# Will this change to a Trainium2 kernel pass its check?

The kernel runs 4 model parts in a row (falcon, t5enc, olmo, t5dec) on the 8 cores of one Trainium2 chip. It is written with Tile and Bass and kept as a source tree under src/, which a build step joins into one file. The check builds it, runs it in the instruction-level simulator with the race detector on, and compares the outputs with a reference. The source before the change passes.

## The change

~~~diff
--- a/src/t5dec/config.py
+++ b/src/t5dec/config.py
@@ -25,7 +25,7 @@
 )
 UNITS_B = ("V2 X0", "V3 G0 K4")
 UNITS_C = ("K5", "K6 V4 V5 K7")
-UNITS_X = ("v6 w6", "v7 w7", "", "")
-WARM_MIX2, WARM_U2 = 13, 7
+UNITS_X = ("v6", "w6", "v7", "w7")
+WARM_MIX2 = 10
 DOWN_AHEAD, DOWN_BEHIND = (0, 1, 2), (3, 4, 5, 6, 7)
 
--- a/src/t5dec/cross.py
+++ b/src/t5dec/cross.py
@@ -86,22 +86,21 @@
     ps[1] = cross_scores(st, 1)
     for par in range(2):
         cross_max(st, 1, par, ps[1][par])
+    cross_transpose(st, 0, 0)
+    cross_evacuate(st, 0, 0, 0)
+    cross_transpose(st, 0, 1)
+    cross_evacuate(st, 0, 1, 0)
+    for par in range(2):
         cross_exp(st, 1, par, ps[1][par])
-    cross_transpose(st, 0, 0)
-    cross_evacuate(st, 0, 0)
     units(st, UNITS_X[1])
-    cross_transpose(st, 0, 1)
-    cross_evacuate(st, 0, 1)
+    cross_mix(st, 0, 0)
     units(st, UNITS_X[2])
-    cross_transpose(st, 1, 0)
-    cross_evacuate(st, 1, 0)
-    cross_mix(st, 0, 0)
+    cross_mix(st, 0, 1)
     units(st, UNITS_X[3])
-    cross_mix(st, 0, 1)
-    cross_transpose(st, 1, 1)
-    cross_evacuate(st, 1, 1, 5)
-    cross_mix(st, 1, 0)
     send(0, cross_mixed(st, 0))
-    cross_mix(st, 1, 1)
+    for par in range(2):
+        cross_transpose(st, 1, par)
+        cross_evacuate(st, 1, par)
+        cross_mix(st, 1, par)
     send(1, cross_mixed(st, 1))
 
--- a/src/t5dec/ffn.py
+++ b/src/t5dec/ffn.py
@@ -1,19 +1,19 @@
 from src.common.config import ACTF, ALU, F32, KD, P
-from src.t5dec.config import T
+from src.t5dec.config import T, half
 def ffn_banks(st):
     for n in range(5):
         st.t[f"ffps{n}"] = st.bank("ff", [P, 2, T], n=n)
     st.t["ffup4"] = st.bank("ff_up", [P, T])
 def ffn_part(st, n, which):
     return st.t["ffup4"][:] if (n, which) == (4, 1) else st.t[f"ffps{n}"][:, which, :]
-def ffn_matmuls(st, n, u_all, slots):
+def ffn_matmuls(st, n, u_all, a):
     for which, name in enumerate(("wg", "wu")):
-        for k in slots:
+        for k in range(KD):
             w = st.t[f"{name}{k // 4}"][:].rearrange("p k (q n) -> p k n q", n=5)
-            first = k == 0 and (which == 0 or n == 4)
-            last = k == KD - 1 and (which == 1 or n == 4)
-            u = u_all[:, 8 * (k % 2) + k // 2, :]
-            st.sum(ffn_part(st, n, which), [(w[:, k % 4, n, :], u)], start=first, stop=last)
+            first = (a, k) == (0, 0) and (which == 0 or n == 4)
+            last = (a, k) == (1, KD - 1) and (which == 1 or n == 4)
+            pair = (w[:, k % 4, n, :], u_all[:, a, k, :])
+            st.sum(ffn_part(st, n, which)[:, half(a)], [pair], start=first, stop=last, skip_group_check=True)
 def ffn_hidden(st, n, rsb):
     nc = st.nc
     gs, gl, us = (st.tile(f"{name}{n}", [P, T], F32) for name in ("gs", "gl", "us"))
--- a/src/t5dec/plan.py
+++ b/src/t5dec/plan.py
@@ -17,7 +17,7 @@
 BANKS = dict(
     g_a=5, hT=(4, 5), qsT=2, rsb1=5, ksT=3, ss=(2, 3), vs=1, ss_r=4, ss_p=5, ss_m=4,
     v=0, xs=5, g_c=5, g_m=4, o=(2, 3), o_row=4,
-    qc=(2, 3), rs2=1, cs=((4, 6), (2, 4)), cs_p=((1, 6), (1, 2)), cs_m=(7, 3), cs_x=(0, 6), co=(2, 4), co_row=5,
+    qc=(2, 3), rs2=1, cs=((4, 6), (2, 4)), cs_p=((1, 6), (1, 2)), cs_m=(7, 3), cs_x=(0, 6), co=(2, 3), co_row=5,
     x2n=(0, 1), ff=(2, 4, 5, 6, 7), ff_up=3, rs3=0, rsb3=1, down=(0, 1),
 )
 UNIT_BANKS = (0, 1)
--- a/src/t5dec/project.py
+++ b/src/t5dec/project.py
@@ -1,6 +1,6 @@
 from src.common.config import ACTF, ALU, F32, P
 from src.common.norms import token_squares
-from src.t5dec.config import T
+from src.t5dec.config import HALF, T, half
 def gained_residual(st, name, res, gain):
     out = st.tile(name, [P, 2, T], F32)
     for m in range(2):
@@ -24,6 +24,19 @@
         nc.vector.tensor_tensor(out=xT[:, m, :], in0=ps[m][:], in1=res[:, m, :], op=ALU.add)
         nc.scalar.activation(out=sq[:, m, :], in_=xT[:, m, :], func=ACTF.Square)
     return xT, sq
+def project_half(st, a, weight, x, res, resg, gain):
+    nc, tokens = st.nc, half(a)
+    cols = st.t[weight][:].rearrange("p k (q m) -> p k m q", m=2)
+    ps, u = st.bank("co", [P, 2, HALF], n=a), st.tile(f"co_u{a}", [P, 2, HALF])
+    st.project(lambda m: ps[:, m, :], lambda k, m: cols[:, k, m, :], x)
+    for m in range(2):
+        nc.vector.scalar_tensor_tensor(
+            out=u[:, m, :], in0=ps[:, m, :], scalar=gain[:, m : m + 1], in1=resg[:, m, tokens], op0=ALU.mult, op1=ALU.add
+        )
+    xT = st.t["co_x"][:, :, tokens]
+    nc.vector.tensor_tensor(out=xT, in0=ps[:], in1=res[:, :, tokens], op=ALU.add)
+    nc.scalar.activation(out=st.t["co_sq"][:, :, tokens], in_=xT, func=ACTF.Square)
+    return u
 def square_row(st, name, sq):
     n = sq.shape[2]
     ps = st.bank(f"{name}_row", [1, n])
--- a/src/t5dec/stages.py
+++ b/src/t5dec/stages.py
@@ -6,13 +6,13 @@
 from src.common.program import Layer
 from src.common.stream import SMALL
 from src.t5dec.config import (
-    DOWN_AHEAD, DOWN_BEHIND, HALF, KF, RT, S, T, UNITS_B, UNITS_C, UNITS_OLMO, WARM_MIX2, WARM_U2, half,
+    DOWN_AHEAD, DOWN_BEHIND, HALF, KF, RT, S, T, UNITS_B, UNITS_C, UNITS_OLMO, WARM_MIX2,
 )
 from src.t5dec.cross import cross_attention
 from src.t5dec.ffn import down_matmuls, ffn_banks, ffn_hidden, ffn_matmuls
 from src.t5dec.memory import OWN_TILES, share_tiles, units
 from src.t5dec.plan import UNIT_BANKS, ffn, first_loads, mem, plan, square, w_down
-from src.t5dec.project import gained_residual, project_residual, residual_by_token, square_row
+from src.t5dec.project import gained_residual, project_half, project_residual, residual_by_token, square_row
 from src.t5dec.selfatt import (
     act_copy, broadcast_tokens, dve_scaled, self_mix, self_probT, self_qk, self_scores, self_softmax, self_v,
     token_inv_rms, x_scales, x_squares, x_transposed,
@@ -42,15 +42,14 @@
 def load_behind_x(st):
     st.stream.load(square(st, "wv") + square(st, "wo") + square(st, "wcq"), gate=st.prog.next_x.rows)
 def landing_zones(st):
-    names = ("mix1_all", "u1_all", "u2_all")
-    st.mix1_all, st.u1_all, st.u2_all = (st.tile(name, [P, KD, T]) for name in names)
-    st.mix2_all = st.tile("mix2_all", [P, 2, KD, HALF])
+    st.mix1_all, st.u1_all = (st.tile(name, [P, KD, T]) for name in ("mix1_all", "u1_all"))
+    st.mix2_all, st.u2_all = (st.tile(name, [P, 2, KD, HALF]) for name in ("mix2_all", "u2_all"))
     st.rows1, st.rows2 = (st.tile(name, [N_CORES, T], F32) for name in ("rows1", "rows2"))
     st.arriving = [st.mix1_all, st.u1_all, st.rows1, st.mix2_all, st.u2_all, st.rows2]
     st.ex.land(*st.arriving)
     st.ex.reuse("own0", "own1", "y0", "y1", "own_y", "part0", "part03")
 def flat(t):
-    return t[:].rearrange("p k t -> p (k t)")
+    return t[:].rearrange("p k t -> p (k t)") if len(t.shape) == 3 else t[:]
 def eight_slots(t, n):
     return flat(t)[:, 1024 * n : 1024 * n + 1024]
 def self_attention(st, last_fold, last_sums, last_scales, last_rows):
@@ -93,18 +92,19 @@
     units(st, UNITS_C[1])
     st.ex.settle("shared")
 def cross(st):
-    cross_attention(st, st.u1_all, st.rows1, lambda a, mix2: st.ex.exchange(
-        f"mix2{a}", st.mix2_all[:, a].rearrange("p k t -> p (k t)"), flat(mix2), SPREAD, group="sends"
-    ))
+    def send(name, land, a, src):
+        st.ex.exchange(f"{name}{a}", flat(land[:, a]), flat(src), SPREAD, group="sends")
+    cross_attention(st, st.u1_all, st.rows1, lambda a, mix2: send("mix2", st.mix2_all, a, mix2))
     st.ex.reuse("mem0", "mem1")
-    st.keep_warm(WARM_MIX2, 3)
-    send_u2 = lambda m, u: st.ex.exchange(f"u2{m}", eight_slots(st.u2_all, m), u[:, m, :], SPREAD, group="sends")
-    parts = [(half(a), lambda k, a=a: st.mix2_all[:, a, k, :]) for a in range(2)]
-    x2, sq2 = project_residual(st, "co", "wco", parts, st.x1, st.x1g, st.t["g_m"], send_u2)
+    x2, sq2 = st.tile("co_x", [P, 2, T], F32), st.tile("co_sq", [P, 2, T])
+    for a in range(2):
+        mixed = lambda k, a=a: st.mix2_all[:, a, k, :]
+        send("u2", st.u2_all, a, project_half(st, a, "wco", mixed, st.x1, st.x1g, st.t["g_m"]))
+        if a == 0:
+            st.keep_warm(WARM_MIX2, 5)
     st.ex.exchange("q2", st.rows2[:], square_row(st, "co", sq2)[:], ROWS, group="sends")
     st.x2n = residual_by_token(st, x2)
     st.stream.load(w_down(st, DOWN_BEHIND), after=st.copied, desc=SMALL)
-    st.keep_warm(WARM_U2, 3)
 def feed_forward(st, stores):
     st.hid_all = st.tile("hid_all", [P, KF, T])
     st.outg = st.tile("outg", [P, N_CORES, CW])
@@ -112,17 +112,13 @@
     st.ex.reuse("part1", "self", "u1", "q1", "mix20", "mix21")
     st.ex.land(st.hid_all, st.outg)
     ffn_banks(st)
-    even, odd = list(range(0, KD, 2)), list(range(1, KD, 2))
-    ffn_matmuls(st, 0, st.u2_all, even)
-    ffn_matmuls(st, 1, st.u2_all, even)
+    for n in range(5):
+        ffn_matmuls(st, n, st.u2_all, 0)
     rs3 = token_inv_rms(st, "rs3", st.rows2)
-    ffn_matmuls(st, 0, st.u2_all, odd)
-    rsb = broadcast_tokens(st, "rsb3", rs3)
     for n in range(5):
-        if n == 1:
-            ffn_matmuls(st, n, st.u2_all, odd)
-        elif n > 1:
-            ffn_matmuls(st, n, st.u2_all, even + odd)
+        ffn_matmuls(st, n, st.u2_all, 1)
+        if n == 0:
+            rsb = broadcast_tokens(st, "rsb3", rs3)
         hid = ffn_hidden(st, n, rsb)
         st.ex.exchange(f"h{n}", eight_slots(st.hid_all, n), hid[:], SPREAD, group="sends")
     dps = [st.bank("down", [P, P], n=h) for h in range(2)]
~~~

## Review

The diff reorders transposes, evacuations, mixes and units in src/t5dec/cross.py and moves co to banks 2 and 3. Which banks, tiles and fourth argument do cross_transpose, cross_evacuate, cross_mix and cross_mixed use in that file?

~~~text
$ cat -n src/t5dec/cross.py | sed -n '1,80p'
1	from src.common.attention import exponents, keys_first, over_sums
2	from src.common.config import ALU, BF16, F32, N_CORES, P, block
3	from src.common.norms import inv_rms
4	from src.common.pe import split_copy
5	from src.t5dec.config import EPS, HALF, HD, S, UNITS_X, half
6	from src.t5dec.memory import units
7	def cross_q(st, a, u_all):
8	    ps = st.bank("qc", [P, 2, HALF], n=a)
9	    st.project(lambda m: ps[:, m, :], lambda k, m: st.t["wcq"][:, k, block(m)], lambda k: u_all[:, k, half(a)])
10	    q = st.tile(f"qcT{a}", [P, 2, HALF])
11	    st.nc.scalar.copy(q[:], ps[:])
12	def cross_scale(st, rows8):
13	    ps = st.bank("rs2", [P, 2])
14	    for pair in range(2):
15	        for a in range(2):
16	            out = ps[HALF * pair : HALF * pair + HALF, a : a + 1]
17	            st.sum(out, [(rows8[:, half(a)], st.const.onesf[0:N_CORES, 0:1])], start=a == 0, stop=a == 1)
18	    rs = inv_rms(st, "rs2", ps[:], EPS, 2)
19	    for name, factor in (("scale2", 0.125), ("scale2n", -0.125)):
20	        scale = st.tile(name, [P, 2], F32)
21	        st.nc.vector.tensor_scalar(out=scale[:], in0=rs[:], scalar1=factor, scalar2=None, op0=ALU.mult)
22	def cross_scores(st, a):
23	    ps = [st.bank("cs", [P, S], n=(a, par)) for par in range(2)]
24	    for chunk in range(2):
25	        cols = slice(512 * chunk, 512 * chunk + 512)
26	        for pair in range(2):
27	            for par in range(2):
28	                rows = slice(HD * par, HD * par + HD)
29	                out = ps[par][HALF * pair : HALF * pair + HALF, cols]
30	                st.sum(out, [(st.t[f"qcT{a}"][rows, pair, :], st.t["kT"][rows, pair, cols])])
31	    return ps
32	def cross_max(st, a, par, ps):
33	    col = slice(2 * a + par, 2 * a + par + 1)
34	    junk = st.t["hT"][:].rearrange("p k t -> p (k t)")[:, 0:S]
35	    st.nc.vector.tensor_scalar(
36	        out=junk, in0=ps[:], scalar1=st.t["scale2n"][:, a : a + 1], scalar2=3.0e38, op0=ALU.mult, op1=ALU.min,
37	        accum_out=st.t["cs_bias"][:, col],
38	    )
39	def cross_exp(st, a, par, ps):
40	    col = slice(2 * a + par, 2 * a + par + 1)
41	    prob = st.tile(f"cs_p{2 * a + par}", [P, S])
42	    scale, bias = st.t["scale2"][:, a : a + 1], st.t["cs_bias"][:, col]
43	    exponents(st.nc, prob[:], ps[:], scale, bias=bias, accum_out=st.t["cs_sum"][:, col])
44	def cross_transpose(st, a, par):
45	    prob = st.t[f"cs_p{2 * a + par}"]
46	    ps = st.t[f"cs_pps{a}{par}"] = st.bank("cs_p", [P, 8, P], BF16, n=(a, par))
47	    keys_first(st.nc, ps[:], prob, st.const.ident[:])
48	def cross_evacuate(st, a, par, dve=8):
49	    ps = st.t[f"cs_pps{a}{par}"]
50	    pT = st.tile(f"cs_pT{2 * a + par}", [P, 8, P])
51	    split_copy(st.nc, pT, ps, dve)
52	def cross_mix(st, a, par):
53	    if par == 0:
54	        st.t[f"cs_mps{a}"] = st.bank("cs_m", [P, 2, HD], n=a)
55	    pT, mps = st.t[f"cs_pT{2 * a + par}"], st.t[f"cs_mps{a}"]
56	    for rt in range(8):
57	        for pair in range(2):
58	            rows, h = slice(HALF * pair, HALF * pair + HALF), 2 * pair + par
59	            one = (pT[:, rt, rows], st.t["v"][:, rt, HD * h : HD * h + HD])
60	            st.sum(mps[rows, par, :], [one], start=par == 0 and rt == 0, stop=par == 1 and rt == 7)
61	def cross_mixed(st, a):
62	    nc = st.nc
63	    sums, mps = st.t["cs_sum"][:, 2 * a : 2 * a + 2], st.t[f"cs_mps{a}"]
64	    mixed = st.tile(f"cs_mixed{a}", [P, 2, HD])
65	    over_sums(nc, mixed[:], mps[:], sums, st.tile(f"cs_rinv{a}", [P, 2], F32)[:], 2, HD)
66	    ps = st.bank("cs_x", [P, 2, HALF], n=a)
67	    cols = mixed[:].rearrange("p r e -> p (r e)").rearrange("p (c m) -> p m c", m=2)
68	    for pair in range(2):
69	        rows = slice(HALF * pair, HALF * pair + HALF)
70	        for m in range(2):
71	            st.sum(ps[rows, m, :], [(cols[:, m, :], st.const.ident[:, rows])], start=m == 0, stop=m == 1)
72	    out = st.tile(f"cs_mix{a}", [P, 2, HALF])
73	    nc.vector.tensor_copy(out=out[:], in_=ps[:])
74	    return out
75	def cross_attention(st, u_all, rows8, send):
76	    for name in ("bias", "sum"):
77	        st.tile(f"cs_{name}", [P, 4], F32)
78	    cross_q(st, 0, u_all)
79	    cross_scale(st, rows8)
80	    ps = {0: cross_scores(st, 0)}
~~~

The lines showed transposes on cs_p (1 and 6, then 1 and 2), mixes on cs_m, cross_mixed on cs_x, and dve=8 by default in cross_evacuate. How does src/t5dec/plan.py, whose BANKS line the diff edits, place the SBUF tiles u2_all, co_u, co_x, co_sq, cs_pT and cs_p?

~~~text
$ cat -n src/t5dec/plan.py | sed -n '1,75p'
1	from src.common.arena import Plan
2	from src.common.config import CW, D, KB, KD, P
3	from src.common.stream import by_rows, one_row
4	from src.t5dec.config import FL, RT
5	SBUF = {
6	    **{f"{name}{n}": 76 + 4 * n for n in range(4) for name in ("mem", "memT")},
7	    **{f"memT{n}": 4 * n - 16 for n in range(4, RT)},
8	    "wck": 56, "wcv": 64, "kT": 72, "v": 176,
9	    "wq": 152, "wv": 160, "wk": 168, "wo": 195, "wcq": 180, "g_a_row": 16, "g_c_row": 203, "g_m_row": 203.5,
10	    "x_squares": 52, "mix1_all": 136, "u1_all": 144, "u2_all": 140, "mix2_all": 188, "outg": 176, "hid_all": 56,
11	    "wco": 92, "wg0": 100, "wu0": 105, "wg1": 110, "wu1": 115,
12	    "wg2": 160, "wu2": 165, "wg3": 170, "wu3": 152,
13	    **{f"wd{n}": at for n, at in enumerate((20, 22.5, 25, 27.5, 120, 157, 0, 2.5))},
14	    **{f"cs_p{n}": 76 + 2 * n for n in range(4)}, **{f"cs_pT{n}": 84 + 2 * n for n in range(4)},
15	    **{f"{name}{n}": 180 + 0.5 * (3 * n + i) for n in range(5) for i, name in enumerate(("gs", "gl", "us"))},
16	}
17	BANKS = dict(
18	    g_a=5, hT=(4, 5), qsT=2, rsb1=5, ksT=3, ss=(2, 3), vs=1, ss_r=4, ss_p=5, ss_m=4,
19	    v=0, xs=5, g_c=5, g_m=4, o=(2, 3), o_row=4,
20	    qc=(2, 3), rs2=1, cs=((4, 6), (2, 4)), cs_p=((1, 6), (1, 2)), cs_m=(7, 3), cs_x=(0, 6), co=(2, 4), co_row=5,
21	    x2n=(0, 1), ff=(2, 4, 5, 6, 7), ff_up=3, rs3=0, rsb3=1, down=(0, 1),
22	)
23	UNIT_BANKS = (0, 1)
24	def plan():
25	    fixed = {name: int(at * KB) for name, at in SBUF.items()}
26	    small = [(124, 128), (148, 152), (192.125, 195), (204, 204.875), (30, 52)]
27	    return Plan(fixed, [(int(lo * KB), int(hi * KB)) for lo, hi in small], BANKS)
28	def square(st, name):
29	    return [st.filled(name, [P, KD, CW], by_rows(st.ins[name[0] + "_" + name[1:]]))]
30	def row(st, name, width):
31	    return [st.filled(f"{name}_row", [1, width], one_row(st.ins[name]))]
32	def mem(st, n):
33	    return [st.filled(f"mem{n}", [P, D], st.ins["mem"][P * n : P * n + P, :])]
34	def first_loads(st):
35	    return row(st, "g_a", D) + row(st, "g_c", CW) + row(st, "g_m", CW)
36	def ffn(st, n):
37	    slots = lambda src: by_rows(st.ins[src])[:, 4 * n : 4 * n + 4, :]
38	    return [st.filled(f"{name}{n}", [P, 4, FL], slots(src)) for name, src in (("wg", "w_gate"), ("wu", "w_up"))]
39	def w_down(st, parts):
40	    src = by_rows(st.ins["w_down"])
41	    return [st.filled(f"wd{n}", [P, 5, CW], src[:, 5 * n : 5 * n + 5, :]) for n in parts]
~~~

plan.py put cs_p0 to cs_p3 from 76, cs_pT0 to cs_pT3 from 84, mem and memT0 to memT3 on 76 plus 4n, memT4 to memT7 from 0; co_u, co_x and co_sq have no fixed place. Which banks and tiles do units such as v6, w6, v7 and w7 use in src/t5dec/memory.py, now split over four UNITS_X places?

~~~text
$ cat -n src/t5dec/memory.py | sed -n '1,75p'
1	from src.common.config import BF16, CW, KD, P, block
2	from src.common.order import run
3	from src.common.pe import split_copy, turn_slots
4	from src.common.routes import to_sibling
5	from src.t5dec.config import RT
6	from src.t5dec.selfatt import gains, own_x_columns
7	OWN_TILES = RT // 2
8	def transpose_mem(st, n, *at):
9	    banks = [st.prog.arena.bank(f"mem{n}_b{bank}", bank, [P, 8, P], BF16) for bank in at]
10	    turn_slots(st.nc, banks, st.t[f"mem{n}"][:], st.const.ident[:])
11	    memT = st.tile(f"memT{n}", [P, KD, P])
12	    for part, ps in enumerate(banks):
13	        split_copy(st.nc, memT[:, block(part, 8), :], ps, 5)
14	def share_tiles(st):
15	    st.ex.land(*(st.tile(f"memT{n}", [P, KD, P]) for n in range(OWN_TILES, RT)))
16	    ends = lambda n, q: (st.t[f"memT{m}"][:, block(q, KD // 4), :] for m in (n, OWN_TILES + n))
17	    moves = [(f"mem{n // 2}", *ends(n, q)) for n in range(OWN_TILES) for q in range(4)]
18	    st.ex.send(to_sibling(moves), "shared", forget=True)
19	    for n in range(OWN_TILES // 2):
20	        st.ex.arrive(f"mem{n}")
21	def mem_slot(st, j, k):
22	    return st.t[f"memT{j}"][:, k, :]
23	def unit_bank(st, name, shape, at):
24	    return st.prog.arena.bank(f"{name}_b{at[0]}", at[0], shape) if at else st.unit_banks.next(shape, name=name)
25	def k_unit(st, j, *at):
26	    ps = unit_bank(st, f"kps{j}", [P, 2, P], at)
27	    for part in range(2):
28	        for ct in range(2):
29	            st.project(
30	                lambda m: ps[:, m, :], lambda k, m: st.t["wck"][:, k, block(m)], lambda k: mem_slot(st, j, k), ms=[ct],
31	                ks=range(8 * part, 8 * part + 8), start=(part, ct) == (0, 0), stop=(part, ct) == (1, 1),
32	            )
33	    st.copies.append(st.nc.scalar.copy(st.t["kT"][:, :, P * j : P * j + P], ps[:]))
34	def v_unit(st, j, *at, parts=(0, 1), evacuate=None):
35	    if parts == (0, 1):
36	        st.t[f"vps{j}"] = unit_bank(st, f"vps{j}", [P, CW], at)
37	    elif 0 in parts:
38	        st.t[f"vps{j}"] = st.bank("v", [P, CW])
39	    ps = st.t[f"vps{j}"]
40	    slots = range(0 if 0 in parts else KD // 2, KD if 1 in parts else KD // 2)
41	    st.sum(ps[:], ((mem_slot(st, j, k), st.t["wcv"][:, k, :]) for k in slots), start=0 in parts, stop=1 in parts)
42	    if 1 in parts:
43	        out = st.t["v"][:, j, :]
44	        st.copies.append(st.nc.vector.tensor_copy(out, ps[:]) if evacuate == "dve" else st.nc.scalar.copy(out, ps[:]))
45	def units(st, order):
46	    st.copies = []
47	    def small_gains(_):
48	        gains(st, "g_c", [P, 2], "o (q k) -> o k q")
49	        gains(st, "g_m", [P, 2], "o (q k) -> o k q")
50	    run(order, {
51	        "T": lambda j, *at: transpose_mem(st, j, *at),
52	        "K": lambda j, *at: k_unit(st, j, *at),
53	        "V": lambda j, *at: v_unit(st, j, *at),
54	        "v": lambda j: v_unit(st, j, parts=(0,), evacuate="dve"),
55	        "w": lambda j: v_unit(st, j, parts=(1,), evacuate="dve"),
56	        "A": lambda _: gains(st, "g_a", [P, KD], "o (p k) -> o k p"),
57	        "X": lambda _: own_x_columns(st),
58	        "G": small_gains,
59	    })
60	    return st.copies
~~~

memory.py showed v on the v bank, and w6 or w7 copying into column j of tile v; cross_mix reads columns 0 to 7. Where do units of UNITS_X[0] to UNITS_X[3] stand in cross_attention around the hunk, so that w7 comes before or after cross_mix of (0, 0) in the changed order?

~~~text
$ cat -n src/t5dec/cross.py | sed -n '78,107p'
78	    cross_q(st, 0, u_all)
79	    cross_scale(st, rows8)
80	    ps = {0: cross_scores(st, 0)}
81	    cross_q(st, 1, u_all)
82	    for par in range(2):
83	        cross_max(st, 0, par, ps[0][par])
84	        cross_exp(st, 0, par, ps[0][par])
85	    units(st, UNITS_X[0])
86	    ps[1] = cross_scores(st, 1)
87	    for par in range(2):
88	        cross_max(st, 1, par, ps[1][par])
89	        cross_exp(st, 1, par, ps[1][par])
90	    cross_transpose(st, 0, 0)
91	    cross_evacuate(st, 0, 0)
92	    units(st, UNITS_X[1])
93	    cross_transpose(st, 0, 1)
94	    cross_evacuate(st, 0, 1)
95	    units(st, UNITS_X[2])
96	    cross_transpose(st, 1, 0)
97	    cross_evacuate(st, 1, 0)
98	    cross_mix(st, 0, 0)
99	    units(st, UNITS_X[3])
100	    cross_mix(st, 0, 1)
101	    cross_transpose(st, 1, 1)
102	    cross_evacuate(st, 1, 1, 5)
103	    cross_mix(st, 1, 0)
104	    send(0, cross_mixed(st, 0))
105	    cross_mix(st, 1, 1)
106	    send(1, cross_mixed(st, 1))
~~~

The lines showed UNITS_X[1] ahead of the hunk's first mix; after the change it is w6, so mixes (0, 0) and (0, 1) come before w7 fills v column 7. The hunk also passes dve=0. Where are split_copy and the unit runner defined, and who else names tile v?

~~~text
$ grep -rnE 'def split_copy|def keys_first|st\.t\["v"\]|"v"[:,]|tile\("v"|class Arena|def bank|def tile|def sum\(|def run\(|skip_group_check|def filled' src
src/main.py:9:def tile_stack_falcon_t5_olmo_t5dec_kernel(tc, ins, outs):
src/common/arena.py:39:class Arena:
src/common/arena.py:42:    def tile(self, plan, name, shape, dtype=BF16, key=None, plus=0, bufs=1):
src/common/arena.py:47:    def bank(self, name, index, shape, dtype=F32):
src/common/order.py:25:def run(script, steps):
src/common/attention.py:13:def keys_first(nc, ps, probs, ident):
src/common/pe.py:24:        nc.tensor.matmul(out, in_, ident, start=start and n == 0, stop=stop, skip_group_check=True)
src/common/pe.py:30:def split_copy(nc, out, ps, first):
src/common/program.py:38:    def tile(self, name, shape, dtype=BF16, **how):
src/common/program.py:41:    def tiles(self, name, count, shape, dtype=BF16, **how):
src/common/program.py:43:    def filled(self, name, shape, src, out=None, **how):
src/common/program.py:46:    def filled_parts(self, name, count, shape, src, key=None):
src/common/program.py:49:    def bank(self, name, shape, dtype=F32, n=()):
src/common/program.py:55:    def banks(self, order):
src/common/planner.py:54:    def run(self):
src/common/planner.py:108:        def run():
src/t5dec/stages.py:24:    def sum(self, out, pairs, **how):
src/t5dec/stages.py:32:    st.tile("v", [P, RT, CW])
src/t5dec/cross.py:59:            one = (pT[:, rt, rows], st.t["v"][:, rt, HD * h : HD * h + HD])
src/t5dec/plan.py:8:    "wck": 56, "wcv": 64, "kT": 72, "v": 176,
src/t5dec/memory.py:38:        st.t[f"vps{j}"] = st.bank("v", [P, CW])
src/t5dec/memory.py:43:        out = st.t["v"][:, j, :]
src/t5dec/memory.py:54:        "v": lambda j: v_unit(st, j, parts=(0,), evacuate="dve"),
src/olmo/stages.py:61:    v = s.vps = [s.bank("v", [P, CW], n=i) for i in range(NT)]
src/olmo/attention.py:27:        open_masked(s.nc, ps[:, i * P :], s.const.causal[:, 0, :], s.const.ident[:], skip_group_check=True)
src/olmo/attention.py:31:        accumulate(s.nc, s.sc[i][h][:], [pair], start=False, skip_group_check=True)
src/olmo/ffn.py:11:    return accumulate(s.nc, s.gu[m][:, j, cols], [pair], start=start, stop=k == KD - 1, skip_group_check=True)
src/olmo/spreads.py:25:        accumulate(nc, ps[:, i, :, :], pairs, start=i == 0, skip_group_check=True)
src/falcon/qkv.py:10:    k.v = k.tile("v", [P, NB, HC, DH + 1])
src/falcon/qkv.py:32:                project_T(nc, lambda f: t[:, f, :size], weight, rhs, [f], ks, start=start, stop=stop, skip_group_check=True)
src/falcon/qkv.py:88:            if name == "v":
src/t5enc/plan.py:94:    e.v, e.ssqcol, e.colf = t("v", [NT, HEADS, DH + 1]), e.tiles("ssqcol", 2, [P, 32]), t("colf", [32], F32)
src/t5enc/ffn.py:63:    accumulate(nc, bank[:, lo:hi], pairs, start=False, then=forget, skip_group_check=True)
~~~

The grep placed split_copy at src/common/pe.py:30, v's tile call at src/t5dec/stages.py:32 and the two uses of v in cross.py:59 and memory.py:43. How does src/common/arena.py turn a fixed place and a bank into tiles, and how does a new tile wait for what lay in those bytes?

~~~text
$ cat -n src/common/arena.py | sed -n '1,65p'
1	from concourse import mybir
2	from src.common.config import BF16, F32, KB, P
3	SBUF_BYTES = 212_480
4	BANK, BANKS = 2048, 8
5	CONST_AT = 209_792
6	X_AT = {"t5enc": 32 * KB, "olmo": 140 * KB, "olmo own": 31 * KB, "t5dec": 128 * KB}
7	def size_of(shape, dtype):
8	    size = mybir.dt.size(dtype)
9	    for n in shape[1:]:
10	        size *= n
11	    return -(-size // 32) * 32
12	class Plan:
13	    def __init__(self, fixed, small, banks=()):
14	        self.fixed, self.free, self.placed = fixed, [list(stretch) for stretch in small], {}
15	        self.banks = dict(banks)
16	        self.asked = set()
17	    def check(self):
18	        entries = {*self.fixed, *(("bank", name) for name in self.banks)}
19	        assert self.asked >= entries, entries - self.asked
20	    def leave(self, n):
21	        self.free[n][0] = self.free[n][1]
22	    def place(self, key, size):
23	        self.asked.add(key)
24	        if key in self.fixed:
25	            return self.fixed[key]
26	        if key not in self.placed:
27	            stretch = next((s for s in self.free if s[0] + size <= s[1]), None)
28	            assert stretch, f"no {size} bytes left for {key}: {self.free}"
29	            self.placed[key] = stretch[0]
30	            stretch[0] += size
31	        return self.placed[key]
32	class Banks:
33	    def __init__(self, arena, order):
34	        self.arena, self.order, self.turn = arena, list(order), 0
35	    def next(self, shape, dtype=F32, name="turn"):
36	        index = self.order[self.turn % len(self.order)]
37	        self.turn += 1
38	        return self.arena.bank(f"{name}_b{index}", index, shape, dtype)
39	class Arena:
40	    def __init__(self, sbuf, psum):
41	        self.sbuf, self.psum = sbuf, psum
42	    def tile(self, plan, name, shape, dtype=BF16, key=None, plus=0, bufs=1):
43	        size = size_of(shape, dtype)
44	        at = plan.place(key or name, size * bufs) + plus
45	        assert shape[0] <= P and at + size * bufs <= SBUF_BYTES, (name, at, size)
46	        return self.sbuf.tile(list(shape), dtype, name=name, offset=at, bufs=bufs)
47	    def bank(self, name, index, shape, dtype=F32):
48	        assert index * BANK + size_of(shape, dtype) <= BANKS * BANK, (name, index)
49	        return self.psum.tile(list(shape), dtype, name=name, offset=BANK * index)
~~~

arena.py showed offsets passed straight to SBUF and PSUM tile calls, with growth in free stretches asserted; those lines hold no wait for prior owners. How does the library treat a read of bytes of a live tile that no instruction has written before?

~~~text
$ grep -rnE '[Uu]ninit|[Uu]nwritten|never written|before (it was |being )?writ|not (been )?written|[Ss]tale|poison' lib/concourse
(library or docs, not printed)
~~~

The library list named a poison file of 0xFF bytes (owned_host_bytes_rust.pyi:28) and did not settle the treatment of an unwritten column. Do docs say what Tile's build or the simulator does with a read that no write precedes in the program order?

~~~text
$ grep -rnE '[Uu]ninit|[Uu]nwritten|never (been )?written|bad read|last writer|0xFF|NaN|before .{0,25}(write|written)|belongs to|no writer' docs
(library or docs, not printed)
~~~

The docs lines, among them PSUM group and foreign-bytes checks (docs/trainium-docs/memories/02-psum.md:169-170), did not settle a read of an SBUF column with no earlier write. Do the library's stubs or simulator name a check on such reads, on another tensor's bytes, or on readers without a writer?

~~~text
$ grep -rnE 'last wrote|potentially conflicting|no (prior|earlier|previous) (write|writer)|without a (prior |previous )?writ|reads? .{0,40}(never|nothing|nobody).{0,20}wr|hold.{0,30}another tensor|[Rr]ead.before.write|undefined (data|read|bytes)' lib/concourse
(library or docs, not printed)
~~~

Those two hits, tile_autobufs.py:3865 and dve_uop.py:553, did not show any check on such reads; that point stays open. The hunk passes 0 as the dve count to cross_evacuate, which cross.py:48-51 gives to split_copy. Does src/common/pe.py emit a copy of zero slots, which the build could reject?

~~~text
$ cat -n src/common/pe.py | sed -n '14,45p'
14	    return last
15	def keep_warm(nc, n, ps, zeros, width=512, **how):
16	    how = {"start": True, "stop": True, **how}
17	    for _ in range(n):
18	        nc.tensor.matmul(ps, zeros[:, 0:P], zeros[:, 0:width], **how)
19	def transposes(nc, pairs, ident):
20	    for out, in_ in pairs:
21	        nc.tensor.transpose(out, in_, ident)
22	def turns(nc, pairs, ident, start=True, stop=True):
23	    for n, (out, in_) in enumerate(pairs):
24	        nc.tensor.matmul(out, in_, ident, start=start and n == 0, stop=stop, skip_group_check=True)
25	def slots(x):
26	    return x.rearrange("t (d k) -> t k d", k=KD)
27	def turn_slots(nc, views, x, ident):
28	    for n, view in enumerate(views):
29	        transposes(nc, ((view[:, i, :], slots(x)[:, 8 * n + i, :]) for i in range(8)), ident)
30	def split_copy(nc, out, ps, first):
31	    if first:
32	        nc.vector.tensor_copy(out=out[:, 0:first, :], in_=ps[:, 0:first, :])
33	    if first < out.shape[1]:
34	        nc.scalar.copy(out[:, first:, :], ps[:, first:, :])
35	def column_to_all(nc, ps, terms, ident, **how):
36	    return accumulate(nc, ps, ((term.broadcast_to([term.shape[0], P]), ident) for term in terms), **how)
37	def row_to_all(nc, ps, row, ones):
38	    return accumulate(nc, ps, [(ones[0:1, :], row)])
39	def row_to_columns(nc, ps, rows, ones):
40	    n = rows.shape[1]
41	    for k in range(n):
42	        accumulate(nc, ps[:, k : k + 1], [(rows[:, k, :], ones[0:1, 0:1])], start=k == 0, stop=k == n - 1)
~~~

split_copy with first=0 makes just the scalar copy (pe.py:31-34), so dve=0 is legal. The earlier grep named src/t5enc/plan.py:94; arena.py lets layers share places, and v column 7 is 176 KB plus 7*512 bytes, so 179.5 to 180 KB. What does the head of src/t5enc/plan.py put over those bytes?

~~~text
$ cat -n src/t5enc/plan.py | sed -n '1,60p'
1	from concourse import bass
2	from src.common.arena import X_AT, Plan
3	from src.common.config import ALU, BF16, CW, D, F32, KB, KD, P, block
4	from src.common.planner import Later, dve_us
5	from src.common.stream import Load, by_blocks
6	from src.t5enc.config import (
7	    DH, FC, HEADS, NB, NF, NT, N_HID, N_NEXT, N_PB, N_PT, N_SEND, N_SN, N_XY, SSQ_GROUPS, STRIP, T,
8	)
9	SBUF = dict(
10	    w_g=0,
11	    strips=20,
12	    w_u=56,
13	    w_o=76, qt=84, kt=87,
14	    w_k=92, w_q=100, w_v=108,
15	    w_d=164,
16	)
17	MIX = 92 * KB
18	HID = (116 * KB, 126 * KB, 92 * KB, 102 * KB)
19	XYRAW = 136 * KB
20	SSQ = 189 * KB + 1344
21	SN = X_AT["olmo"]
22	PB = SN + N_SN * T * 4
23	PT = PB + N_PB * T * 2
24	BANKS = dict(pt=(0, 1), o=2, s=(4, 6))
25	RINGS = dict(start=(5, 2, 4, 3, 0, 1, 6, 7), attention=(3,), hand_over=(4, 5, 6, 7, 3), ffn=range(8))
26	def plan():
27	    fixed = {name: at * KB for name, at in SBUF.items()}
28	    for i in range(6):
29	        fixed |= {f"xy{i}": X_AT["t5enc"] + 4 * KB * i, f"mix{i}": MIX + 4 * KB * i, f"rows{i}": SN + 4 * KB * i}
30	        fixed[f"hid_all{i}"] = HID[i % N_HID]
31	    fixed |= {f"sn{n}": SN + T * 4 * n for n in range(N_SN)}
32	    fixed |= {f"pb{n}": PB + T * 2 * n for n in range(N_PB)}
33	    fixed |= {f"pt{n}": PT + T * 2 * n for n in range(N_PT)}
34	    fixed["xyraw"] = XYRAW
35	    at = 20 * KB
36	    for names, size in (
37	        (("gu0", "gu1", "gu2"), 4 * P), (("gl0", "gl1", "gl2"), 2 * P), (("rb2_0", "rb2_1"), 4 * P),
38	        (("hid0", "hid1", "hid2"), 10 * P), (("sst0", "sst1"), 512),
39	        ([f"outp{n}" for n in range(NT)], 2 * CW),
40	    ):
41	        for name in names:
42	            fixed[name], at = at, at + size
43	    fixed |= {"g_a": 204 * KB, "g_rows": 205 * KB - 256 - 128, "own": X_AT["olmo own"]}
44	    fixed |= {f"ssq_in{n}": SSQ + 512 * n for n in range(3)}
45	    fixed |= {"sumc0": 124 * KB, "sumc1": 124 * KB + 512, "g_m": 187 * KB - 32}
46	    rest = [(204 * KB + 32, 204 * KB + 896 - 256), (184 * KB, 187 * KB - 32), (90 * KB, 92 * KB)]
47	    return Plan(fixed, [(189 * KB, SSQ), (SSQ + 2 * KB, 204 * KB), *rest], BANKS)
48	def plan_first_loads(e, host, after):
49	    nc, rows = e.nc, e.tile("g_rows", [KD, P])
50	    halves = e.filled_parts("w_k", 2, [P, 8, CW], lambda n: by_blocks(e.ins["w_k"][block(n, D // 2), :]), "w_k")
51	    w_q, w_v = (e.filled(name, [P, KD, CW], by_blocks(e.ins[name])) for name in ("w_q", "w_v"))
52	    e.w_k, e.w_q, e.w_v, e.g_a = [one.tile for one in halves], w_q.tile, w_v.tile, e.tile("g_a", [P, KD])
53	    emit = lambda: e.stream.soft(rows[:], e.ins["g_a"][:].rearrange("(k p) -> k p", p=P))
54	    loaded = host.op("t5enc.g_rows", {"pool": (1.0, emit)}, [after], 54, lag=16.0)
55	    turned = Later(lambda: host.tagged("st", (P, KD), BF16, name="gains_t"))
56	    turn = lambda: nc.tensor.transpose(turned.open()[:], rows[:], e.const.ident[0:KD, 0:KD])
57	    t = host.op("t5enc.turn_gains", {"pe": (0.1, turn)}, [loaded], 49, opens="st")
58	    copy = lambda: nc.vector.tensor_copy(e.g_a[:], turned[:])
59	    gains = host.op("t5enc.gains", {"dve": (0.1, copy)}, [t], 5, closes=[t])
60	    def gained(w, k, lo, n):
~~~

t5enc's plan sets w_d at 164 KB but these lines give no size, so w_d likely covers 179.5 to 180 KB and holds finite weights. At the first mix v column 7 then likely holds bytes that w7 did not write. Does any line of the library make an SBUF read of unwritten or foreign bytes an error in the build or the simulator?

~~~text
$ grep -rnE '([Rr]ead|access).{0,70}(uninit|unwritten|never written|not written|poison|released tile|other tile|another tile|different tensor)|(uninit|unwritten|poison).{0,50}(SBUF|sbuf|PSUM|tile|simulat|read)|different tensor' lib/concourse
(library or docs, not printed)
~~~

By default the library does make it an error: lib/concourse/bass_interp_rust.pyi:453 and 462 show a check that raises on a read of unwritten bytes or of another tensor's, unless it is switched off, and timeline_sim.py:176 has the same default. Does the run stop on a bad read in cross_mix of (0, 0), or does something else fail first?

## Verdict

1. The change splits UNITS_X into v6, w6, v7, w7 and moves cross_mix (0, 0) to just after UNITS_X[1], (0, 1) to just after UNITS_X[2]. UNITS_X[3] follows both.
2. v is the first half of a sum; w is the second and copies it into st.t["v"][:, j, :] (memory.py:41-44, 54-55). So column 7 of v is written by w7.
3. cross_mix reads v for rt 0 to 7 (cross.py:56-59). Before, UNITS_X[1] held v7 w7 and stood at cross.py:92, ahead of the first mix at line 98. Now mixes (0, 0) and (0, 1) precede w7.
4. Column 7 lies at 179.5 to 180 KB (plan.py:8). The encoder's w_d starts at 164 KB (t5enc/plan.py:15) and likely covered those bytes, so they are another tensor's or unwritten.
5. The simulator's check of such reads is on by default and raises (bass_interp_rust.pyi:453, 462). This weighs most and likely fires before outputs are compared.
6. dve=0 is closed: pe.py:31-34 then emits the scalar copy alone.
7. Open, not read: whether the build refuses such a read, the half exchanges of u2, co on bank 3 after cs_m, and keep_warm on bank 5. They weigh less.

Forecast: bad read.

## The check

~~~text
tile_stack_falcon_t5_olmo_t5dec.py: 50 modules, 3321 lines
E   concourse.bass_interp.WorkerFailure: Worker process crashed during simulation: 1 (exit code 1), 2 (exit code 1), 3 (exit code 1), 4 (exit code 1), 5 (exit code 1), 6 (exit code 1), 7 (exit code 1), 8 (exit code 1)
E   Worker 1 raised RuntimeError: Attempt to read data for sbuf tensor v_17108 (id: 384) accessed memory that's potentially conflicting with
E     - w_d1_11722 (debug: Some(OpDebugInfo(OpDebugInfoData { op_name: None, tensorizer_id: None, filename: Some("tile_stack_falcon_t5_olmo_t5dec.py"), lineno: Some(105), bass_funcname: Some("common_arena__Arena.tile"), kernel_name: Some("test_tile_stack_falcon_t5_olmo_t5dec:timed_kernel/t5enc_stages__start"), 
E    [len(self.mem_ids) = 629]
E   caused by RuntimeError: in instruction I-24010: OpDebugInfo(OpDebugInfoData { op_name: None, tensorizer_id: None, filename: Some("tile_stack_falcon_t5_olmo_t5dec.py"), lineno: Some(371), bass_funcname: Some("common_pe__accumulate"), kernel_name: Some("test_tile_stack_falcon_t5_olmo_t5dec:timed_kernel/t5dec_stages__cross"), 
E   (The other workers' errors are in this exception's `raised`, and on stderr.)
1 failed
~~~

## Finding the cause

The run did stop on a read of v, in accumulate under t5dec's cross, where the bytes were last written through w_d1 from t5enc's start, so the mix ran before w7 filled column 7. Do both halves of unit 7 ahead of the first mix cure it, with the new order of transposes and mixes kept?

The message names sbuf tensor v, read in accumulate under t5dec's cross, whose bytes were last written through w_d1 of t5enc's start. cross_mix reads all eight columns of v (cross.py:56-59), and column 7 is written by the copy of w7 (memory.py:41-44, 55). The change set UNITS_X in src/t5dec/config.py to v6, w6, v7, w7 and put cross_mix (0, 0) right after UNITS_X[1] and cross_mix (0, 1) right after UNITS_X[2]. At the first mix, v6 and w6 have been emitted, while v7 comes after it and w7 after the second mix. Column 7 therefore still holds the encoder's w_d1 bytes. Before the change, v7 w7 were in UNITS_X[1], ahead of both mixes.

~~~diff
--- a/src/t5dec/config.py
+++ b/src/t5dec/config.py
@@ -25,7 +25,7 @@
 )
 UNITS_B = ("V2 X0", "V3 G0 K4")
 UNITS_C = ("K5", "K6 V4 V5 K7")
-UNITS_X = ("v6", "w6", "v7", "w7")
+UNITS_X = ("v6 w6", "v7 w7", "", "")
 WARM_MIX2 = 10
 DOWN_AHEAD, DOWN_BEHIND = (0, 1, 2), (3, 4, 5, 6, 7)
 
~~~

The mixes will find column 7 of v written by w7, so the read of w_d1's bytes should no longer stop the run. The check likely passes; the half exchanges of u2, the new banks of co and the warm-up on bank 5 were not read to the end and remain a smaller risk.

~~~text
tile_stack_falcon_t5_olmo_t5dec.py: 50 modules, 3321 lines
Relative error of output 0 in the simulator: 4.741e-03
Relative error of output 1 in the simulator: 6.374e-03
Relative error of output 2 in the simulator: 7.225e-03
Relative error of output 3 in the simulator: 8.225e-03
1 passed
~~~

## Why

The changed UNITS_X in src/t5dec/config.py and the new order in src/t5dec/cross.py put w7 after cross_mix (0, 0) and cross_mix (0, 1). In src/t5dec/memory.py w7 copies into column 7 of tile v, while each cross_mix reads columns 0 to 7. The run stopped on a read of v, in accumulate under t5dec's cross, potentially conflicting with w_d1 of t5enc. The message names no column; column 7 is inferred from the source order. Restoring the UNITS_X line, with the rest of the change kept, passed; that line also moves w6 and v7, so the runs do not isolate w7 alone.

Here the order with w7 emitted after the first two mixes, each reading all eight columns of v, failed, and the order with w7 ahead of the first mix held, as in the source before the change.

Read before the verdict: src/t5dec/cross.py:1-80, src/t5dec/plan.py:1-75, src/t5dec/memory.py:1-75, src/t5dec/cross.py:78-107, src/common/arena.py:1-65, src/common/pe.py:14-45, src/t5enc/plan.py:1-60.
